# Will this change to a Trainium2 kernel pass its check?

The kernel runs 4 model parts in a row (aimv2, gmlpb, mamba370, rnnt) on the 8 cores of one Trainium2 chip. It is written with Tile and Bass and kept as a source tree under src/, which a build step joins into one file. The check builds it, runs it in the instruction-level simulator with the race detector on, and compares the outputs with a reference. The source before the change passes.

## The change

~~~diff
--- a/src/aimv2/attention.py
+++ b/src/aimv2/attention.py
@@ -7,6 +7,7 @@
 from src.common import vectors
 from src.common.dims import LN_EXP
 from src.common.feed import Feed, warm
+from src.common.flips import flip_out
 from src.common.section import finished, section
 from src.gmlpb.position import permute
 PIECES = (0, 0, 0, 3, 3, 3, 3, 3, 4, 4)
@@ -24,10 +25,12 @@
         qkv_weight(k, 0, w[0])
         norm.load(4)
         qkv_weight(k, 1, w[1])
-        warm(k, k.bank[7], 12)
-        gains(k, ga, k.bank[2])
+        view = gains(k, ga, k.bank[2])
+        warm(k, k.bank[7], 8)
         feed, scaled = Feed(), {}
         def between(i):
+            if i == 0:
+                flip_out(k, k["ga"][:].unsqueeze(1), *view)
             if i == 1:
                 scaled[0] = (k.dve, scale_weight(k, 0, w[0], nc.vector, k.dve))
             if i == 3:
@@ -58,7 +61,7 @@
         k.act.hold(nc.tensor)
         k.pe.hold(nc.gpsimd)
         permute(k)
-        k.stream.issue("down00")
+        k.stream.issue("wzv")
         attend.weights(0, 0)
         for b in range(3):
             for g in range(3):
--- a/src/aimv2/dense.py
+++ b/src/aimv2/dense.py
@@ -8,30 +8,39 @@
 from src.gmlpb.loads import constants
 from src.gmlpb.position import Turn
 from src.mamba370 import weights
-ISSUE = {1: "win2", 2: "down10", 3: "down12", 5: "wout1", 6: "wpg", 7: "mwo00"}
+ISSUE = {1: "down01", 2: "win1", 3: "win0", 5: "wout1", 6: "down11", 7: "down12"}
 def dense(k):
     nc = k.nc
     with section(k, "aimv2_dense"):
         rows = constants(k, k.io[0])
-        ready = k.act(nc.scalar.activation(k["hf"][:, 1:2], k["hdt"][:, 1:2], ACT.Exp))
+        k.act(nc.scalar.activation(k["hf"][:, 1:2], k["hdt"][:, 1:2], ACT.Exp))
         added, c = project(k)
-        k.stream.issue("down02")
+        k.stream.issue("wpg")
+        k.stream.take(nc.vector)
         turn = Turn(k)
         turn.tiles(k.bank[4:6])
         ready = norm(k, added, c)
         nc.scalar.preload_act_table_set(SILU)
         for _ in range(2):
             copied = turn.copy(nc.scalar, k.act)
-        ready = gate_up(k, ready, lambda g: k.stream.issue(ISSUE[g]) if g in ISSUE else None)
+        def behind(g):
+            if g in ISSUE:
+                k.stream.issue(ISSUE[g])
+            if g == 1:
+                weights.halves(k)
+            if 2 <= g <= 4:
+                weights.fold(k, g - 2)
+        ready = gate_up(k, ready, behind)
         nc.scalar.preload_act_table_set(LN_EXP)
         copied[0].hold(nc.tensor, copied[1])
-        ready = down_first(k, 0, k.bank[4], ready)
-        turn.tiles([k.bank[5], k.bank[7]])
-        warm(k, k.bank[3], 6)
-        ready = dense_in.norm_in(k, ready, [k.bank[6]])
+        k.dve.hold(nc.tensor, ready)
+        *_, ready = down_first(k, 0, k.bank[4])
+        turn.tiles([k.bank[b] for b in (5, 7, 3, 6)])
+        warm(k, k.bank[0], 4)
+        ready = dense_in.norm_in(k, ready, [k.bank[4]])
         nc.scalar.preload_act_table_set(GELU)
-        for _ in range(2):
-            copied = turn.copy(nc.scalar, k.act)
+        for engine, lane in ((nc.scalar, k.act), (nc.scalar, k.act), (nc.vector, k.dve), (nc.vector, k.dve)):
+            copied = turn.copy(engine, lane)
         k.io[0].hold(nc.tensor, rows)
         k.io[0].hold(nc.vector, rows)
         done = dense_in.second_half(k, ready, k.bank[0:3])
@@ -43,14 +52,15 @@
         nc.scalar.preload_act_table_set(GELU)
         banks = [k.bank[b] for b in (3, 6, 7, 5)]
         copied[0].hold(nc.tensor, copied[1])
+        k.act.hold(nc.tensor, done[0])
         counts = dense_in.first_half(k, banks)
         k.act.hold(nc.tensor, done[2])
-        turn.tiles(k.bank[0:3] + [k.bank[4]])
+        turn.tiles(k.bank[0:2])
         dense_in.gelu_first(k, counts, banks)
-        for _ in range(4):
+        for _ in range(2):
             turned = turn.copy(nc.vector, k.dve)
-        finished(k, "wposT", turned, (k.act, copied[1]))
-        finished(k, ["bank0", "bank1", "bank2"], turned, (k.pe, k.pe.n))
-        weights.halves(k)
-        weights.fold(k, 0)
+        k.stream.issue("mwo01")
+        last = warm(k, k.bank[4], 8)
+        finished(k, ["wposT", "bank0", "bank1"], turned, (k.pe, last))
+        finished(k, "bank2", (k.act, done[2]), (k.pe, last))
 
--- a/src/aimv2/down.py
+++ b/src/aimv2/down.py
@@ -1,27 +1,33 @@
 from src.common.dims import ABC, ALU, D
-def down_first(k, n, bank, ready=None, last_use=False):
+from src.common.section import finished
+def down_first(k, n, bank, between=1):
     nc, pe, dve = k.nc, k.pe, k.dve
-    if ready:
-        dve.hold(nc.tensor, ready)
     for f in range(22):
         k.stream.ready(nc.tensor, f"down{n}{f // 8}")
         last = nc.tensor.matmul(bank[0:ABC, :], k["hid"][:, f, 0:ABC], k[f"down{n}{f // 8}"][:, f % 8, :], start=f == 0, stop=f == 21)
-    c = pe(last)
-    for j in range(3):
-        k.stream.release(f"down{n}{j}", pe, c, last=last_use)
-    pe.hold(nc.vector, c)
-    cols = slice(512 * n, 512 * n + 512)
-    return dve(nc.vector.tensor_tensor(k["y0_0"][:, cols], bank[0:ABC, :], k["x1_0"][:, cols], ALU.add))
+        if f == 21:
+            c = pe(last)
+            for j in range(3):
+                k.stream.release(f"down{n}{j}", pe, c, last=False)
+            pe.hold(nc.vector, c)
+            cols = slice(512 * n, 512 * n + 512)
+            c = dve(nc.vector.tensor_tensor(k["y0_0"][:, cols], bank[0:ABC, :], k["x1_0"][:, cols], ALU.add))
+            finished(k, "y0_0", (dve, c))
+        if f % between == between - 1:
+            yield c if f == 21 else None
 def down_rest(k, bank):
     nc, pe, dve = k.nc, k.pe, k.dve
     for f in range(22):
         for n in range(2):
             k.stream.ready(nc.tensor, f"down{n}{f // 8}")
             last = nc.tensor.matmul(bank[D * n:D * n + D, :], k["hid"][:, f, ABC:ABC + D], k[f"down{n}{f // 8}"][:, f % 8, :], start=f == 0, stop=f == 21)
-    c = pe(last)
-    for n in range(2):
-        for j in range(3):
-            k.stream.release(f"down{n}{j}", pe, c)
-    pe.hold(nc.vector, c)
-    return dve(nc.vector.tensor_tensor(k["y0_1"][:], bank[:], k["x1_1"][:], ALU.add))
+        if f == 21:
+            c = pe(last)
+            for n in range(2):
+                for j in range(3):
+                    k.stream.release(f"down{n}{j}", pe, c)
+            pe.hold(nc.vector, c)
+            finished(k, "y0_1", (dve, dve(nc.vector.tensor_tensor(k["y0_1"][:], bank[:], k["x1_1"][:], ALU.add))))
+        if f % 2:
+            yield
 
--- a/src/aimv2/gate_up.py
+++ b/src/aimv2/gate_up.py
@@ -6,7 +6,7 @@
         name = f"{('gate', 'up')[which]}{f // 4}"
         return name, k[name][:, :, 128 * (f % 4):128 * (f % 4) + 128]
     return "gu5", k["gu5"][:, which, :, 128 * (f - 20):128 * (f - 20) + 128]
-def gate_up(k, ready, issue):
+def gate_up(k, ready, behind):
     nc, pe, act, dve = k.nc, k.pe, k.act, k.dve
     h2T, hid = k["h2T"], k["hid"]
     banks = Ring([(k.bank[2 * i], k.bank[2 * i + 1]) for i in range(2)])
@@ -38,6 +38,6 @@
         pe.hold(nc.vector, read[1])
         sg_read[g] = dve(nc.vector.tensor_tensor(hid[:, f0:f0 + cnt], sg[:, 0:cnt], view[1], ALU.mult))
         banks.give((act, c), (dve, sg_read[g]))
-        issue(g)
+        behind(g)
     return dve.n
 
--- a/src/aimv2/plan.py
+++ b/src/aimv2/plan.py
@@ -1,5 +1,5 @@
 from src.aimv2.config import DIM, T
-from src.common.arena import RECV
+from src.common.arena import EXTRA, RECV
 from src.common.arena import WORK as W
 from src.common.dims import ABC, BF16, D, F32, OWN
 XT, XN, PT = 5, 4, 8
@@ -21,8 +21,8 @@
     "nmb0": (W + 48128, [128, 512], BF16),
     "nmb1": (W + 49152, [128, 512], BF16),
     "mixn": (W + 50176, [128, 4, 128], BF16),
-    "send1a": (W + 51200, [128, 8, ABC], BF16),
-    "send1b": (W + 52736, [128, 8, D], BF16),
+    "send1a": (W + 57344, [128, 8, ABC], BF16),
+    "send1b": (EXTRA + 6144, [128, 8, D], BF16),
     "mx": (W + 53760, [128, 10, 4], F32),
     "nm": (W + 53920, [128, 10], F32),
     "rinv": (W + 53984, [128, 12], F32),
--- a/src/aimv2/qkv.py
+++ b/src/aimv2/qkv.py
@@ -1,11 +1,10 @@
 from src.aimv2.config import CHUNKS, VTILES
 from src.common.dims import ALU
-from src.common.flips import flip, flip_out
+from src.common.flips import flip
 def gains(k, lane, bank):
     k.pool(k.nc.gpsimd.memset(k["v"][:, :, 128:129], 1.0))
     lane.hold(k.nc.tensor)
-    view, c = flip(k, bank, k["garows"], 8, 1)
-    return flip_out(k, k["ga"][:].unsqueeze(1), view, c)
+    return flip(k, bank, k["garows"], 8, 1)
 def scale_weight(k, i, lane, engine, mine):
     lane.hold(engine)
     k.dve.hold(engine)
--- a/src/common/stream.py
+++ b/src/common/stream.py
@@ -2,38 +2,42 @@
 from src.common.lanes import Lane
 from src.common.section import finished
 class Stream:
-    def __init__(self, k, loads):
+    def __init__(self, k, loads, slots):
         self.k, self.loads, self.next = k, loads, 0
-        self.slot = [Lane(k.tc, f"slot{s}") for s in range(SLOTS)]
-        self.place = {load[0]: i for i, load in enumerate(loads)}
-        self.credit, self.arrival, self.freed = [()] * SLOTS, {}, set()
-        k.lanes += self.slot
-        k.loose |= set(self.slot)
+        self.lane = [Lane(k.tc, f"slot{s}") for s in range(SLOTS)]
+        self.slot = {load[0]: s for load, s in zip(loads, slots, strict=True)}
+        self.holder, self.freed = {}, set()
+        self.credit, self.arrival = {}, {}
+        k.lanes += self.lane
+        k.loose |= set(self.lane)
     def restart(self):
-        self.credit, self.arrival = [()] * SLOTS, {}
+        self.credit, self.arrival = {}, {}
+    def take(self, engine):
+        name, shape, _ = self.loads[self.next]
+        s = self.slot[name]
+        old = self.holder.get(s)
+        assert old is None or old in self.freed, f"{name} would overwrite {old}, which is still in use"
+        for lane, count in self.credit.pop(s, ()):
+            lane.hold(engine, count)
+        self.holder[s] = name
+        self.next += 1
+        return self.k.place(name, RING + SLOT * s, shape)
     def issue(self, upto):
         k = self.k
-        while self.next <= self.place[upto]:
-            name, shape, parts = self.loads[self.next]
-            s = self.next % SLOTS
-            old = self.loads[self.next - SLOTS][0] if self.next >= SLOTS else None
-            assert old is None or old in self.freed, f"{name} would overwrite {old}, which is still in use"
-            for lane, count in self.credit[s]:
-                lane.hold(k.nc.sync, count)
-            t = k.place(name, RING + SLOT * s, shape)
+        while upto not in self.holder.values() or self.holder[self.slot[upto]] != upto:
+            name, _, parts = self.loads[self.next]
+            t, lane = self.take(k.nc.sync), self.lane[self.slot[name]]
             for where, src in parts(k):
-                self.slot[s].dma(k.nc.sync.dma_start(out=t[where], in_=src))
-            self.arrival[name] = self.slot[s].n
-            self.credit[s] = ()
-            finished(k, name, (self.slot[s], self.slot[s].n))
-            self.next += 1
+                lane.dma(k.nc.sync.dma_start(out=t[where], in_=src))
+            self.arrival[name] = lane.n
+            finished(k, name, (lane, lane.n))
     def ready(self, engine, *names):
         for name in names:
             if name in self.arrival:
-                self.slot[self.place[name] % SLOTS].hold(engine, self.arrival[name])
+                self.lane[self.slot[name]].hold(engine, self.arrival[name])
     def release(self, name, lane, count, last=True):
-        s = self.place[name] % SLOTS
-        arrived = [(self.slot[s], self.arrival[name])] if name in self.arrival else []
+        s = self.slot[name]
+        arrived = [(self.lane[s], self.arrival[name])] if name in self.arrival else []
         finished(self.k, name, *arrived, (lane, count))
         if last:
             self.credit[s] = ((lane, count),)
--- a/src/gmlpb/dense_out.py
+++ b/src/gmlpb/dense_out.py
@@ -1,5 +1,5 @@
-from src.aimv2.down import down_rest
 from src.common.dims import ABC, ALU
+from src.common.feed import warm
 from src.common.section import finished, section
 from src.mamba370.own import norm_in
 from src.mamba370.weights import tap_diagonals
@@ -22,6 +22,6 @@
         c = dve(nc.vector.tensor_tensor(y[:], k.bank[5][0:ABC, :], k["y0_0"][:, 0:512], ALU.add))
         finished(k, "y1", (dve, c))
         finished(k, "send4", (dve, norm_in(k, c, k.bank[6])))
-        down_rest(k, k.bank[4])
+        warm(k, k.bank[4], 8)
         tap_diagonals(k)
 
--- a/src/gmlpb/spatial.py
+++ b/src/gmlpb/spatial.py
@@ -1,8 +1,7 @@
-from src.aimv2.down import down_first
 from src.common.dims import ABC
+from src.common.feed import warm
 from src.common.section import finished, section
 from src.gmlpb.config import TILE
-from src.mamba370.weights import fold
 def spatial(k):
     nc, pe = k.nc, k.pe
     with section(k, "gmlpb_spatial"):
@@ -22,7 +21,5 @@
         finished(k, "send3", copied[2], copied[3])
         for b in range(4):
             finished(k, f"bank{b}", (pe, pe.n), copied[b])
-        down_first(k, 1, k.bank[4])
-        fold(k, 1)
-        fold(k, 2)
+        warm(k, k.bank[4], 8)
 
--- a/src/main.py
+++ b/src/main.py
@@ -22,6 +22,6 @@
     }
 def tile_stack_aimv2_gmlpb_mamba370_rnnt_kernel(tc, ins, outs):
     k = Kit(tc, ins, outs, [CONSTS, VECTORS, AIMV2, GMLPB, MAMBA, RNNT])
-    k.stream = Stream(k, schedule.LOADS)
+    k.stream = Stream(k, schedule.LOADS, schedule.SLOT)
     schedule.run(k)
 
--- a/src/mamba370/loads.py
+++ b/src/mamba370/loads.py
@@ -9,6 +9,6 @@
             ((ALL, ALL, slice(256, 260)), k.ins["mamba370_w_dt"].rearrange("(k p) n -> p k n", p=128))]
 def _out(n, h):
     return lambda k: [(ALL, k.ins["mamba370_w_o"][1024 * h:1024 * h + 1024, 512 * n:512 * n + 512].rearrange("(k p) n -> p k n", p=128))]
-W_IN = [("wzv", [128, 2, 8, 256], _zv), ("wpg", [128, 8, 260], _pg)]
+W_IN = [("wzv", [128, 2, 8, 256], _zv), ("wpg", [128, 8, 260], _pg), ("wf", [128, 4, 772], None)]
 W_OUT = [[(f"mwo{n}{h}", [128, 8, 512], _out(n, h)) for h in range(2)] for n in range(2)]
 
--- a/src/mamba370/plan.py
+++ b/src/mamba370/plan.py
@@ -1,22 +1,21 @@
-from src.common.arena import RECV
+from src.common.arena import EXTRA, RECV
 from src.common.arena import WORK as W
 from src.common.dims import AB, BF16, CORES, F32
 from src.mamba370.config import DIM, T
 PLAN = {
-    "wf": (W + 6144, [128, 4, 772], BF16),
     "dtap": (W + 41728, [128, 16, 128], BF16),
     "hn": (W + 16896, [AB, 512], BF16),
     "mjunk": (W + 17920, [AB, 512], BF16),
     "send4": (W + 18944, [128, 4, AB], BF16),
     "mstats": (W + 64896, [128, 8], F32),
     "recv4": (RECV + 8704, [128, CORES, 4, AB], BF16),
-    "mhT": (W + 20480, [128, 4, T], BF16),
-    "pre": (W + 24576, [128, 4, 516], BF16),
-    "u": (W + 28704, [128, 4, T], BF16),
-    "zs": (W + 32800, [128, 2, T], BF16),
-    "xb": (W + 34848, [4, T], F32),
-    "ab": (W + 36896, [4, T], F32),
-    "dt": (W + 38944, [4, T], F32),
+    "mhT": (W + 20448, [128, 4, T], BF16),
+    "pre": (W + 24544, [128, 4, 516], BF16),
+    "u": (W + 28672, [128, 4, T], BF16),
+    "zs": (W + 9728, [128, 2, T], BF16),
+    "xb": (EXTRA, [4, T], F32),
+    "ab": (EXTRA + 2048, [4, T], F32),
+    "dt": (EXTRA + 4096, [4, T], F32),
     "run": (W + 47872, [4, T], F32),
     "th0": (W + 49920, [128, T], BF16),
     "th1": (W + 50944, [128, T], BF16),
@@ -29,9 +28,9 @@
     "fdo": (W + 57728, [128, 768], BF16),
     "dg": (W + 59264, [128, 4, 128], F32),
     **{f"ltd{i}": (W + 61312 + 1024 * i, [128, 4, 128], BF16) for i in range(2)},
-    **{f"lto{i}": (W + (63360 if i == 0 else 4096), [128, 768], BF16) for i in range(2)},
-    "mix": (W, [128, T], F32),
-    "send5": (W + 2048, [128, CORES, 2, AB], BF16),
+    **{f"lto{i}": (W + (63360 if i == 0 else 8192), [128, 768], BF16) for i in range(2)},
+    "mix": (W + 6144, [128, T], F32),
+    "send5": (EXTRA + 6144, [128, CORES, 2, AB], BF16),
     "recv5": (RECV + 12800, [128, CORES, 2, AB], BF16),
     "mg": (W + 24576, [128, 16, AB], BF16),
     "sq": (W + 26624, [128, 16, AB], BF16),
--- a/src/mamba370/sequence.py
+++ b/src/mamba370/sequence.py
@@ -1,4 +1,5 @@
-from src.common.dims import LN_EXP
+from src.aimv2.down import down_first, down_rest
+from src.common.feed import Feed
 from src.common.section import finished, section
 from src.mamba370 import link
 from src.mamba370.mix import Mix
@@ -12,7 +13,7 @@
             lane.hold(nc.tensor, c)
         ran = steps(k, p, k.bank[0])
         k.pe.hold(nc.sync)
-        k.stream.issue("rdn1")
+        k.stream.issue("rwo")
         nc.scalar.preload_act_table_set(EXP)
         p.tile(2, nc.scalar, k.act)
         p.tile(3, nc.vector, k.dve)
@@ -32,16 +33,21 @@
         mix.fade(0)
         mix.spread(1, ran)
         k.dve.hold(nc.tensor, got)
-        g0 = p.gate(0, k.bank[1])
+        p.gate(0, k.bank[1])
+        p.gate(1, k.bank[2])
+        k.stream.release("wf", k.pe, k.pe.n)
+        feed = Feed(down_first(k, 1, k.bank[7], 2), down_rest(k, k.bank[0]))
+        k.dve.hold(nc.tensor)
+        feed.take(3)
         for h in range(4):
             mix.product(h, vd)
+            feed.take(4)
             if h < 3:
                 mix.fade(h + 1)
                 if h < 2:
                     mix.spread(h + 2, ran)
-            if h == 0:
-                p.gate(1, k.bank[2])
             if h % 2:
                 end = mix.finish(h // 2)
         finished(k, "send5", (k.dve, end))
+        feed.drain()
 
--- a/src/rnnt/last.py
+++ b/src/rnnt/last.py
@@ -10,6 +10,7 @@
     nc = k.nc
     with section(k, "last"):
         rows = biases(k, k.io[2])
+        k.stream.issue("rdn1")
         padded = k.pool(nc.gpsimd.memset(k["trC"][:], 0.0))
         nc.scalar.preload_act_table_set(LN_EXP)
         gained, squared = own.gains_out(k)
--- a/src/schedule.py
+++ b/src/schedule.py
@@ -11,8 +11,16 @@
 from src.mamba370.sequence import sequence
 from src.rnnt.last import last
 from src.rnnt import loads as rnnt_loads
-LOADS = [*gmlpb_loads.POSITION, *aimv2_loads.FIRST, *aimv2_loads.DOWN[0], *gmlpb_loads.W_IN, *aimv2_loads.DOWN[1],
-         *gmlpb_loads.W_OUT, *mamba_loads.W_IN, *mamba_loads.W_OUT[0], *rnnt_loads.GATES, *mamba_loads.W_OUT[1], *rnnt_loads.DENSE]
+LOADS = [*gmlpb_loads.POSITION, *aimv2_loads.FIRST, *mamba_loads.W_IN, *aimv2_loads.DOWN[0], *gmlpb_loads.W_IN, *gmlpb_loads.W_OUT,
+         *aimv2_loads.DOWN[1], *mamba_loads.W_OUT[0], *rnnt_loads.GATES, *rnnt_loads.DENSE[:2], *mamba_loads.W_OUT[1], *rnnt_loads.DENSE[2:]]
+SLOT = [*range(14), 0,
+        1, 2, 3,
+        4, 5, 6,
+        7, 8, 9, 10, 11,
+        12, 13, 0,
+        1, 2,
+        7, 8, 9, 10,
+        11, 3, 4, 5, 6, 12, 13]
 def run(k):
     outs = k.outs
     consts.build(k)
~~~

## Review

The diff moves send1a to W + 57344 and send1b to EXTRA + 6144 in the src/aimv2/plan.py hunk. Which other tiles of this plan lie around W + 57344?

~~~text
$ cat -n src/aimv2/plan.py | sed -n '1,60p'
1	from src.aimv2.config import DIM, T
2	from src.common.arena import RECV
3	from src.common.arena import WORK as W
4	from src.common.dims import ABC, BF16, D, F32, OWN
5	XT, XN, PT = 5, 4, 8
6	PLAN = {
7	    "hT": (W, [128, 8, T], BF16),
8	    "wqkv": (W + 20480, [128, 8, 3, 128], BF16),
9	    "qT": (W + 26624, [128, T], BF16),
10	    "kT": (W + 29184, [128, T], BF16),
11	    "v": (W + 31744, [128, 10, 132], BF16),
12	    "garows": (W + 34400, [8, 128], BF16),
13	    "ga": (W + 34400 + 256, [128, 8], F32),
14	    "stats1": (W + 34688, [128, 2, 16], F32),
15	    "junk0": (W + 34816, [128, DIM], BF16),
16	    "junk1": (W + 36864, [128, DIM], BF16),
17	    **{f"xn{i}": (W + 38912 + 2048 * i, [128, DIM], BF16) for i in range(XN)},
18	    **{f"xt{i}": (W + 47104 + 2048 * i, [128, DIM], BF16) for i in range(XT)},
19	    **{f"pT{i}": (W + 38912 + 1024 * i, [128, 512], BF16) for i in range(PT)},
20	    "diag": (W + 47104, [128, 4, 128], BF16),
21	    "nmb0": (W + 48128, [128, 512], BF16),
22	    "nmb1": (W + 49152, [128, 512], BF16),
23	    "mixn": (W + 50176, [128, 4, 128], BF16),
24	    "send1a": (W + 51200, [128, 8, ABC], BF16),
25	    "send1b": (W + 52736, [128, 8, D], BF16),
26	    "mx": (W + 53760, [128, 10, 4], F32),
27	    "nm": (W + 53920, [128, 10], F32),
28	    "rinv": (W + 53984, [128, 12], F32),
29	    "recv1a": (RECV, [128, 8, ABC], BF16),
30	    "recv1b": (RECV + 1536, [128, 8, D], BF16),
31	    "x1_0": (W, [ABC, DIM], F32),
32	    "x1_1": (W + 4096, [128, 512], F32),
33	    "h2_0": (W + 6144, [ABC, DIM], BF16),
34	    "h2_1": (W + 8192, [128, 512], BF16),
35	    "h2T": (W + 9216, [128, 8, OWN], BF16),
36	    "y0_0": (W + 12352, [ABC, DIM], BF16),
37	    "y0_1": (W + 14400, [128, 512], BF16),
38	    "stats2": (W + 15424, [128, 16], F32),
39	    "hid": (W + 32768, [128, 22, OWN], BF16),
40	    "sg0": (W + 39808, [128, 3, OWN], BF16),
41	    "sg1": (W + 40768, [128, 3, OWN], BF16),
42	    "xo_0": (W + 59136, [ABC, DIM], BF16),
43	    "xo_1": (W + 61184, [128, 512], BF16),
44	    "gm_0": (W + 62208, [ABC, DIM], BF16),
45	    "gm_1": (W + 64256, [128, 512], BF16),
46	}
~~~

The plan places hid at W + 32768, x1_0 at W, x1_1 at W + 4096, y0_0 at W + 12352 and y0_1 at W + 14400; the diff moves down_first(1) and down_rest, which use them, into sequence. Which tiles of the mamba370 plan, old and moved, overlap these ranges or each other?

~~~text
$ cat -n src/mamba370/plan.py | sed -n '1,60p'
1	from src.common.arena import RECV
2	from src.common.arena import WORK as W
3	from src.common.dims import AB, BF16, CORES, F32
4	from src.mamba370.config import DIM, T
5	PLAN = {
6	    "wf": (W + 6144, [128, 4, 772], BF16),
7	    "dtap": (W + 41728, [128, 16, 128], BF16),
8	    "hn": (W + 16896, [AB, 512], BF16),
9	    "mjunk": (W + 17920, [AB, 512], BF16),
10	    "send4": (W + 18944, [128, 4, AB], BF16),
11	    "mstats": (W + 64896, [128, 8], F32),
12	    "recv4": (RECV + 8704, [128, CORES, 4, AB], BF16),
13	    "mhT": (W + 20480, [128, 4, T], BF16),
14	    "pre": (W + 24576, [128, 4, 516], BF16),
15	    "u": (W + 28704, [128, 4, T], BF16),
16	    "zs": (W + 32800, [128, 2, T], BF16),
17	    "xb": (W + 34848, [4, T], F32),
18	    "ab": (W + 36896, [4, T], F32),
19	    "dt": (W + 38944, [4, T], F32),
20	    "run": (W + 47872, [4, T], F32),
21	    "th0": (W + 49920, [128, T], BF16),
22	    "th1": (W + 50944, [128, T], BF16),
23	    "runc": (W + 51968, [128, 4, 4], F32),
24	    "dtc": (W + 52032, [128, 4, 4], F32),
25	    "vd": (W + 52096, [128, 4, 4, 64], BF16),
26	    "gtd": (W + 54144, [128, 4, 128], BF16),
27	    "gto": (W + 55168, [128, 768], BF16),
28	    "fdd": (W + 56704, [128, 4, 128], BF16),
29	    "fdo": (W + 57728, [128, 768], BF16),
30	    "dg": (W + 59264, [128, 4, 128], F32),
31	    **{f"ltd{i}": (W + 61312 + 1024 * i, [128, 4, 128], BF16) for i in range(2)},
32	    **{f"lto{i}": (W + (63360 if i == 0 else 4096), [128, 768], BF16) for i in range(2)},
33	    "mix": (W, [128, T], F32),
34	    "send5": (W + 2048, [128, CORES, 2, AB], BF16),
35	    "recv5": (RECV + 12800, [128, CORES, 2, AB], BF16),
36	    "mg": (W + 24576, [128, 16, AB], BF16),
37	    "sq": (W + 26624, [128, 16, AB], BF16),
38	    "y2": (W + 22528, [AB, DIM], BF16),
39	}
~~~

The aimv2 plan gave hid, x1 and y0 their offsets, while EXTRA and RECV come from src.common.arena. What sizes do EXTRA, RECV, WORK, RING and SLOT have, and which tiles in any plan are placed on EXTRA?

~~~text
$ grep -rnE '^(EXTRA|RECV|WORK|RING|SLOTS?|AB|ABC|D|OWN|T|DIM|CORES)\b.*=|^[A-Z, _]+ = .*[0-9]+$|EXTRA' src
src/aimv2/config.py:2:T, DIM, HID, HEADS = 1280, 1024, 2816, 8
src/aimv2/config.py:3:SCALE, EPS = 0.088388348, 1e-5
src/aimv2/config.py:4:TILES = 10
src/aimv2/plan.py:5:XT, XN, PT = 5, 4, 8
src/common/arena.py:3:KB = 1024
src/common/arena.py:5:CONST = 0
src/common/arena.py:6:RECV = 6 * KB
src/common/arena.py:7:WORK = 22 * KB
src/common/arena.py:8:RING = 86 * KB
src/common/arena.py:9:SLOT = 8 * KB
src/common/arena.py:10:SLOTS = 14
src/common/arena.py:11:EXTRA = RING + SLOT * SLOTS
src/common/dims.py:4:CORES = 8
src/common/dims.py:6:STEPS, SEQ = 10, 6
src/common/dims.py:7:A, B, C, D = 60, 4, 32, 64
src/common/dims.py:8:AB, ABC, OWN = A + B, A + B + C, A + B + C + D
src/common/vectors.py:6:ROWS = 72
src/gmlpb/config.py:1:T, DIM, HALF, TILE, TILES = 768, 512, 1536, 96, 16
src/gmlpb/plan.py:1:from src.common.arena import EXTRA, RECV
src/gmlpb/plan.py:5:WPP = [W + 12352, W + 13888, W + 16640, W + 18176, *(EXTRA + 1536 * i for i in range(4))]
src/mamba370/config.py:1:T, DIM, INNER, HEADS, HEAD = 512, 1024, 2048, 4, 64
src/mamba370/config.py:2:Z, VAL, PUT, GET, DT = 0, 256, 512, 640, 768
src/rnnt/config.py:1:DIM, GATES, MLP = 512, 1536, 2048
src/rnnt/config.py:2:EPS = 1e-5
src/rnnt/mlp.py:5:HALF = 30
~~~

WORK is 22 KB, RING 86 KB, EXTRA = RING + SLOT * SLOTS, and AB, ABC, OWN are 64, 96, 160. With T = 512, the moved u ends at W + 32768 where hid starts. Which gmlpb tiles overlap hid, x1_0, x1_1, y0_0, y0_1, send1a and send1b?

~~~text
$ cat -n src/gmlpb/plan.py | sed -n '1,50p'
1	from src.common.arena import EXTRA, RECV
2	from src.common.arena import WORK as W
3	from src.common.dims import ABC, BF16, CORES, F32
4	from src.gmlpb.config import DIM, HALF, T
5	WPP = [W + 12352, W + 13888, W + 16640, W + 18176, *(EXTRA + 1536 * i for i in range(4))]
6	PLAN = {
7	    **{f"wpp{i}": (WPP[i], [ABC, CORES, ABC], BF16) for i in range(8)},
8	    "y1": (W + 15552, [ABC, DIM], BF16),
9	    "wposT": (W + 20480, [ABC, CORES, T], BF16),
10	    "gs": (W + 41728, [ABC, HALF], BF16),
11	    "bs": (W + 44800, [ABC, HALF], BF16),
12	    "brow": (W + 47872, [128, HALF], BF16),
13	    "gxn": (W + 50976, [ABC, DIM], BF16),
14	    "ghT": (W + 52000, [128, 4, ABC], BF16),
15	    "gstats": (W + 52768, [ABC, 32], F32),
16	    "gv": (W + 52896, [ABC, HALF], F32),
17	    "send3": (W + 52896, [ABC, CORES, 2, ABC], BF16),
18	    "prod": (W + 55968, [ABC, 16, ABC], BF16),
19	    "gvn": (W + 59040, [ABC, HALF], BF16),
20	    "uT": (W + 62112, [ABC, 16, ABC], BF16),
21	    "recv2": (RECV + 2560, [ABC, CORES, 192], BF16),
22	    "recv3": (RECV + 5632, [ABC, CORES, 2, ABC], BF16),
23	}
~~~

The gmlpb plan puts wpp0 and wpp1 over y0_0 and y0_1 and wposT at W + 20480 to W + 32768, below hid. Hazards so far: y0 against wpp, longer hid and x1, the new SLOT list with wf taken in order, and PE generators. In which order does src/schedule.py run the sections that decide them?

~~~text
$ cat -n src/schedule.py | sed -n '1,60p'
1	from src.aimv2 import loads as aimv2_loads
2	from src.aimv2.attention import attention
3	from src.aimv2.dense import dense
4	from src.common import consts, exchange, outputs, vectors
5	from src.common.dims import AB, ABC
6	from src.common.section import section
7	from src.gmlpb import loads as gmlpb_loads
8	from src.gmlpb.dense_out import dense_out
9	from src.gmlpb.spatial import spatial
10	from src.mamba370 import loads as mamba_loads
11	from src.mamba370.sequence import sequence
12	from src.rnnt.last import last
13	from src.rnnt import loads as rnnt_loads
14	LOADS = [*gmlpb_loads.POSITION, *aimv2_loads.FIRST, *aimv2_loads.DOWN[0], *gmlpb_loads.W_IN, *aimv2_loads.DOWN[1],
15	         *gmlpb_loads.W_OUT, *mamba_loads.W_IN, *mamba_loads.W_OUT[0], *rnnt_loads.GATES, *mamba_loads.W_OUT[1], *rnnt_loads.DENSE]
16	def run(k):
17	    outs = k.outs
18	    consts.build(k)
19	    attention(k)
20	    turn = "R e S t -> S e R t"
21	    exchange.send(k, (k["recv1a"][:], k["send1a"][:], turn), (k["recv1b"][:], k["send1b"][:], turn))
22	    with section(k, "vectors"):
23	        vectors.turn(k, k.bank[4:6])
24	    dense(k)
25	    exchange.send(k, (k["recv2"][:], k["gvn"][:].rearrange("p (s f) -> p s f", s=8), "R t S f -> S t R f"))
26	    spatial(k)
27	    exchange.send(k, (k["recv3"][:], k["send3"][:], "R f S q t -> S f R q t"))
28	    dense_out(k)
29	    exchange.send(k, (k["recv4"][:], k["send4"][:], "R p q l -> S p R q l"))
30	    sequence(k)
31	    exchange.send(k, (k["recv5"][:], k["send5"][:], "R p S f l -> S p R f l"))
32	    last(k)
33	    first, rest, y1 = outputs.gather(k, ("y0_first", k["y0_0"][:]), ("y0_rest", k["y0_1"][:]), ("y1_all", k["y1"][:]))
34	    outputs.store(k, outs[0], first, ABC)
35	    outputs.store_last(k, outs[0], rest)
36	    outputs.store(k, outs[1], y1, ABC)
37	    y2, = outputs.gather(k, ("y2_all", k["y2"][:]))
38	    outputs.store(k, outs[2], y2, AB)
39	    outputs.store_halves(k, outs[3], outputs.gather_halves(k, k["y3"]))
~~~

schedule.py runs attention, dense, spatial, dense_out, sequence and last, with exchanges between, and outputs.gather reads y0_0 and y0_1 after last(k). The diff assigns 42 slots to LOADS by position and frees by name. Which names do the load lists hold in which order, and where in src are they issued, released, restarted or cached as wf?

~~~text
$ grep -rnE '^(POSITION|FIRST|DOWN|W_IN|W_OUT|GATES|DENSE) ?=|stream\.(issue|release|restart)|^ISSUE|\("(gate|up|gu5|wpos|win|wout|r[a-z]+)[0-9]?", \[|"wf"|f"(win|gate|up|wpos|wout)\{' src
src/aimv2/down.py:11:        k.stream.release(f"down{n}{j}", pe, c, last=last_use)
src/aimv2/down.py:24:            k.stream.release(f"down{n}{j}", pe, c)
src/aimv2/project.py:20:        k.stream.release(f"wo{j}", pe, c)
src/aimv2/dense.py:11:ISSUE = {1: "win2", 2: "down10", 3: "down12", 5: "wout1", 6: "wpg", 7: "mwo00"}
src/aimv2/dense.py:18:        k.stream.issue("down02")
src/aimv2/dense.py:25:        ready = gate_up(k, ready, lambda g: k.stream.issue(ISSUE[g]) if g in ISSUE else None)
src/aimv2/attention.py:47:        k.stream.issue("up4")
src/aimv2/attention.py:61:        k.stream.issue("down00")
src/aimv2/loads.py:11:FIRST = [(f"wo{j}", [128, 4, 1024], _cols("aimv2_w_o", 0, 1024, 512 * j, 512 * j + 512)) for j in range(2)]
src/aimv2/loads.py:14:FIRST += [("gu5", [128, 2, 8, 256], _two(2560, 256))]
src/aimv2/loads.py:15:DOWN = [[(f"down{n}{j}", [128, 8, 512], _down(n, j, cnt)) for j, cnt in enumerate((8, 8, 6))] for n in range(2)]
src/aimv2/gate_up.py:29:                        k.stream.release(name, pe, c)
src/common/section.py:6:    k.stream.restart()
src/common/vectors.py:5:FIRST = {"gmlpb_g_a0": 0, "gmlpb_b_a0": 4, "mamba370_g_a": 8, "mamba370_g_o": 16, "taps": 32, "rnnt_g_m": 48, "rnnt_b_m": 52, "rnnt_b_mup": 56}
src/gmlpb/dense_in.py:10:        out.append((f"win{f // 1024}", f % 1024, step))
src/gmlpb/dense_in.py:69:        k.stream.release(f"win{j}", pe, pe.n)
src/gmlpb/dense_out.py:14:            k.stream.ready(nc.tensor, f"wout{h}")
src/gmlpb/dense_out.py:16:                last = nc.tensor.matmul(k.bank[5][0:ABC, :], prod[:, u, :], k[f"wout{h}"][:, u % 8, :], start=u == 0, stop=False)
src/gmlpb/dense_out.py:20:            k.stream.release(f"wout{h}", pe, c)
src/gmlpb/loads.py:17:POSITION = [(f"wp{h}", [ABC, 4, T], _w_pos(h)) for h in range(2)]
src/gmlpb/loads.py:18:W_IN = [(f"win{j}", [128, 4, 1024], _w_in(j)) for j in (1, 2, 0)]
src/gmlpb/loads.py:19:W_OUT = [(f"wout{h}", [ABC, 8, DIM], _w_out(h)) for h in range(2)]
src/gmlpb/position.py:12:            k.stream.release(name, k.pool, c)
src/mamba370/project.py:20:            last = k.nc.tensor.matmul(bank[0:m, :], k["wf"][:, kt, lo:lo + m], k["mhT"][:, kt, :], start=kt == 0, stop=kt == 3)
src/mamba370/sequence.py:15:        k.stream.issue("rdn1")
src/mamba370/plan.py:6:    "wf": (W + 6144, [128, 4, 772], BF16),
src/mamba370/own.py:39:                k.stream.release(f"mwo{n}{h}", pe, c)
src/mamba370/weights.py:8:    nc, dve, wf, cols = k.nc, k.dve, k["wf"], column(k, "mamba370_g_a", 8)
src/mamba370/weights.py:18:    k.stream.release(name, dve, dve(last), last=part > 0)
src/mamba370/loads.py:12:W_IN = [("wzv", [128, 2, 8, 256], _zv), ("wpg", [128, 8, 260], _pg)]
src/mamba370/loads.py:13:W_OUT = [[(f"mwo{n}{h}", [128, 8, 512], _out(n, h)) for h in range(2)] for n in range(2)]
src/rnnt/drive.py:22:        k.stream.release(f"rin{h}", pe, c)
src/rnnt/loop.py:61:        k.stream.release(f"rback{h}", pe, pe.n)
src/rnnt/mlp.py:90:        k.stream.release(name, pe, c)
src/rnnt/loads.py:13:GATES = [(f"rin{h}", [128, 2, 3, 512], _gates("rnnt_w_in", h, [(0, 0, 3)])) for h in range(2)]
src/rnnt/loads.py:15:DENSE = [("rwo", [128, 4, 512], _plain("rnnt_w_o", 0, 512, 0, 512))]
~~~

Load order is wp0, wp1, wo0, wo1, ten middle entries likely gate and up, gu5, so wf lands in slot 3 after wo1 and down10 to down12 in 12, 13, 0; section.py line 6 calls restart, and the diff's k.stream.release of wf in sequence.py calls finished for it through Stream.release. How does a section order tiles and banks across its edge, with and without finished?

~~~text
$ cat -n src/common/section.py | sed -n '1,60p'
1	from contextlib import contextmanager
2	@contextmanager
3	def section(k, name):
4	    for lane in k.lanes:
5	        lane.restart()
6	    k.stream.restart()
7	    k.used, k.early, done = {}, {}, {}
8	    with k.tc.tile_critical(name=name, done=done):
9	        yield
10	        ends = [(lane, lane.n) for lane in k.lanes if lane.n and lane not in k.loose]
11	        for tensor_name, tensor in k.used.items():
12	            for lane, count in k.early.get(tensor_name, ends):
13	                done.setdefault((lane.sem, count), []).append(tensor[:])
14	        for lane in k.lanes:
15	            if lane.n:
16	                done.setdefault((lane.sem, lane.n), [])
17	    k.used = None
18	def finished(k, names, *at):
19	    for n in [names] if isinstance(names, str) else names:
20	        k.early[n] = at
~~~

section.py answers: a used tile ends at its finished entries, else at the last count of each lane outside k.loose. Open hazards are banks 0 and 7 for down_first and down_rest, PE waits in sequence, and wf release. In sequence.py, from the diff, which banks are still being read when bank 7 and bank 0 are taken, and what holds PE?

~~~text
$ cat -n src/mamba370/sequence.py | sed -n '1,60p'
1	from src.common.dims import LN_EXP
2	from src.common.section import finished, section
3	from src.mamba370 import link
4	from src.mamba370.mix import Mix
5	from src.mamba370.project import Project, in_order, steps
6	EXP = "exp_and_others"
7	def sequence(k):
8	    nc = k.nc
9	    with section(k, "mamba_sequence"):
10	        p = Project(k, k.bank[1:3], k.bank[3:5])
11	        for lane, c in in_order(k):
12	            lane.hold(nc.tensor, c)
13	        ran = steps(k, p, k.bank[0])
14	        k.pe.hold(nc.sync)
15	        k.stream.issue("rdn1")
16	        nc.scalar.preload_act_table_set(EXP)
17	        p.tile(2, nc.scalar, k.act)
18	        p.tile(3, nc.vector, k.dve)
19	        p.tile(0, nc.scalar, k.act)
20	        p.conv(2)
21	        cols = link.columns(k, ran, k.bank[0])
22	        p.tile(1, nc.scalar, k.act)
23	        p.conv(3)
24	        mix = Mix(k, k.bank[5:7], None)
25	        mix.spread(0, ran)
26	        p.conv(0)
27	        p.conv(1)
28	        got = link.links(k, p.u[3], [k.bank[1], k.bank[2], k.bank[0]])
29	        vd = link.values(k, p.u[1], k.bank[7])
30	        mix.acc = k.bank[3:5]
31	        k.dve.hold(nc.tensor, p.u[1])
32	        mix.fade(0)
33	        mix.spread(1, ran)
34	        k.dve.hold(nc.tensor, got)
35	        g0 = p.gate(0, k.bank[1])
36	        for h in range(4):
37	            mix.product(h, vd)
38	            if h < 3:
39	                mix.fade(h + 1)
40	                if h < 2:
41	                    mix.spread(h + 2, ran)
42	            if h == 0:
43	                p.gate(1, k.bank[2])
44	            if h % 2:
45	                end = mix.finish(h // 2)
46	        finished(k, "send5", (k.dve, end))
~~~

sequence.py lines 28 to 29 hand banks 1, 2, 0 to link.links and bank 7 to link.values; their readers are still open. The dense.py hunk moves halves and fold between gate_up groups. On which engines do halves and fold in mamba370/weights.py read wzv and wpg and write wf, and which waits do they issue?

~~~text
$ cat -n src/mamba370/weights.py | sed -n '1,45p'
1	from src.common.dims import ALU
2	from src.common.vectors import column
3	def halves(k):
4	    taps = column(k, "taps", 16)
5	    k.dve(k.nc.vector.tensor_scalar(taps, taps, 0.5, None, ALU.mult))
6	    k.dve(k.nc.vector.tensor_scalar(k["ghalf"][:], column(k, "mamba370_g_a", 8)[:, 4:8], 0.5, None, ALU.mult))
7	def fold(k, part):
8	    nc, dve, wf, cols = k.nc, k.dve, k["wf"], column(k, "mamba370_g_a", 8)
9	    name, src, n = ("wpg", k["wpg"], 260) if part == 2 else ("wzv", k["wzv"][:, part], 256)
10	    k.stream.ready(nc.vector, name)
11	    lo, g, half = 256 * part, k["ghalf"][:] if part == 0 else cols[:, 4:8], (0.5, ALU.mult) if part == 0 else (None,)
12	    for kt in range(4):
13	        last = nc.vector.tensor_scalar(wf[:, kt, lo:lo + n], src[:, kt, 0:n], cols[:, kt:kt + 1], half[0], ALU.mult, *half[1:])
14	    dve(last)
15	    dve.hold(nc.vector)
16	    for kt in range(4):
17	        last = nc.vector.scalar_tensor_tensor(wf[:, kt, lo:lo + n], src[:, kt + 4, 0:n], g[:, kt:kt + 1], wf[:, kt, lo:lo + n], ALU.mult, ALU.add)
18	    k.stream.release(name, dve, dve(last), last=part > 0)
19	def tap_diagonals(k):
20	    nc = k.nc
21	    for j in range(16):
22	        last = nc.vector.tensor_scalar(k["dtap"][:, j, :], k["ident"][:], column(k, "taps", 16)[:, j:j + 1], None, ALU.mult)
23	    k.dve(last)
~~~

halves and fold run on nc.vector: line 10 calls stream.ready for wzv or wpg, lines 14 to 15 order ghalf and wf, line 18 releases wzv after part 1 and wpg after part 2. Next, from sequence.py lines 21, 28 and 29: which engines read bank 0 and bank 7 in src/mamba370/link.py, and does the latest dve count cover them?

~~~text
$ cat -n src/mamba370/link.py | sed -n '1,70p'
1	from src.common.dims import ALU, BF16
2	from src.mamba370.config import BEHIND, T
3	def columns(k, ready, bank):
4	    nc, pe, dve = k.nc, k.pe, k.dve
5	    dve.hold(nc.tensor, ready)
6	    for r in range(4):
7	        for i, src in enumerate(("run", "dt")):
8	            last = nc.tensor.transpose(bank[:, 16 * i + 4 * r:16 * i + 4 * r + 4], k[src][:, 128 * r:128 * r + 128], k["identf"][0:4, 0:4])
9	    pe.hold(nc.vector, pe(last))
10	    dve(nc.vector.tensor_scalar(k["runc"][:], bank[:, 0:16].rearrange("p (r h) -> p r h", r=4), -1.0, None, ALU.mult))
11	    return dve(nc.vector.tensor_copy(k["dtc"][:], bank[:, 16:32].rearrange("p (r h) -> p r h", r=4)))
12	def values(k, ready, bank):
13	    nc, pe, dve = k.nc, k.pe, k.dve
14	    dve.hold(nc.tensor, ready)
15	    ps = bank[:].bitcast(BF16)
16	    for r in range(4):
17	        for f in range(2):
18	            last = nc.tensor.transpose(ps[:, 256 * r + 128 * f:256 * r + 128 * f + 128], k["u"][:, f, 128 * r:128 * r + 128], k["ident"][:])
19	    pe.hold(nc.vector, pe(last))
20	    dve.hold(nc.vector)
21	    dt = k["dtc"][:].rearrange("p r h -> p (r h)").unsqueeze(2).to_broadcast([128, 16, 64])
22	    return dve(nc.vector.tensor_tensor(k["vd"][:].rearrange("p r h e -> p (r h) e"), ps.rearrange("p (g e) -> p g e", e=64), dt, ALU.mult))
23	def links(k, ready, banks):
24	    nc, pe, dve, act = k.nc, k.pe, k.dve, k.act
25	    dve.hold(nc.tensor, ready)
26	    places = ((banks[0], 0), (banks[1], 0), (banks[2], 0), (banks[1], 384))
27	    counts = {}
28	    for a in (0, 2, 1, 3):
29	        bank, at = places[a]
30	        t0 = 128 * a
31	        counts[a] = pe(nc.tensor.matmul(bank[:, at:at + T - t0], k["u"][:, 2, t0:t0 + 128], k["u"][:, 3, t0:T], start=True, stop=True))
32	    for a in (0, 2, 1, 3):
33	        bank, at = places[a]
34	        pe.hold(nc.vector, counts[3] if a == 1 else counts[a])
35	        if a < 3:
36	            lo, n = BEHIND[a]
37	            dve(nc.vector.tensor_copy(k["gto"][:, lo:lo + n], bank[:, at + 128:at + 128 + n]))
38	        last = dve(nc.vector.tensor_tensor(k["gtd"][:, a, :], bank[:, at:at + 128], k["causal"][:], ALU.mult))
39	    return last
~~~

link.py shows that nc.vector alone reads banks 0 and 7 there, at lines 10, 11, 22 and 37 to 38, so the added dve hold on PE covers them. The attention.py hunk delays flip_out to between(0) and keeps its source in bank 2. Does anything at attention.py reuse bank 2 before that, and does ga come before every scale_weight?

~~~text
$ cat -n src/aimv2/attention.py | sed -n '1,75p'
1	from src.aimv2.attend import Attend
2	from src.aimv2.loads import own_rows, qkv_weight
3	from src.aimv2.norm import Norm
4	from src.aimv2.plan import XT
5	from src.aimv2.qkv import gains, project, scale_weight, values
6	from src.aimv2.scores import Scores
7	from src.common import vectors
8	from src.common.dims import LN_EXP
9	from src.common.feed import Feed, warm
10	from src.common.section import finished, section
11	from src.gmlpb.position import permute
12	PIECES = (0, 0, 0, 3, 3, 3, 3, 3, 4, 4)
13	def attention(k):
14	    nc = k.nc
15	    with section(k, "aimv2_attention"):
16	        norm = Norm(k, k.bank[0:2])
17	        nc.scalar.preload_act_table_set(LN_EXP)
18	        norm.load(0)
19	        ga, w = k.io[XT], k.io[XT + 1:]
20	        ga.dma(nc.sync.dma_start(out=k["garows"][:], in_=k.ins["aimv2_g_a"].rearrange("(k p) -> k p", p=128)))
21	        norm.load(1)
22	        norm.load(2)
23	        norm.load(3)
24	        qkv_weight(k, 0, w[0])
25	        norm.load(4)
26	        qkv_weight(k, 1, w[1])
27	        warm(k, k.bank[7], 12)
28	        gains(k, ga, k.bank[2])
29	        feed, scaled = Feed(), {}
30	        def between(i):
31	            if i == 1:
32	                scaled[0] = (k.dve, scale_weight(k, 0, w[0], nc.vector, k.dve))
33	            if i == 3:
34	                scaled[1] = (k.dve, scale_weight(k, 1, w[1], nc.vector, k.dve))
35	                qkv_weight(k, 2, w[2])
36	                scaled[2] = (k.pool, scale_weight(k, 2, w[2], nc.gpsimd, k.pool))
37	                feed.add(project(k, 0, 0, norm, k.bank[2], scaled[0]), project(k, 1, 0, norm, k.bank[3], scaled[1]))
38	            if i == 6:
39	                feed.add(values(k, 0, norm, k.bank[4], scaled[2]))
40	            if i == 7:
41	                feed.add(project(k, 0, 1, norm, k.bank[2], scaled[0]), project(k, 1, 1, norm, k.bank[3], scaled[1]))
42	            feed.take(PIECES[i])
43	        norm.run(between)
44	        own = own_rows(k, k.io[XT + 4])
45	        k.pool.hold(nc.gpsimd, k.pool(nc.gpsimd.memset(k["h0"][:], 0.0)))
46	        rows = vectors.load(k, k.io[XT + 5])
47	        k.stream.issue("up4")
48	        feed.add(project(k, 0, 2, norm, k.bank[2], scaled[0]), project(k, 1, 2, norm, k.bank[3], scaled[1]))
49	        feed.drain()
50	        k.act.hold(nc.tensor)
51	        k.dve.hold(nc.tensor)
52	        scores = Scores(k, k.bank[0:2])
53	        attend = Attend(k, scores, [k.bank[b] for b in (2, 3, 6, 7)], k.bank[4:6])
54	        feed.add(values(k, 1, norm, k.bank[5], scaled[2]), values(k, 2, norm, k.bank[4], scaled[2]))
55	        while feed.take():
56	            scores.step(2, 0)
57	        scores.step(12, 0)
58	        k.act.hold(nc.tensor)
59	        k.pe.hold(nc.gpsimd)
60	        permute(k)
61	        k.stream.issue("down00")
62	        attend.weights(0, 0)
63	        for b in range(3):
64	            for g in range(3):
65	                if g < 2:
66	                    attend.weights(b, g + 1)
67	                elif b < 2:
68	                    attend.weights(b + 1, 0)
69	                if g == 0 and b:
70	                    placed = attend.place(b - 1)
71	                attend.products(b, g, lambda r: scores.step(1 + r % 2, b + 1))
72	            attend.normalize(b)
73	        end = attend.place(2)
74	        finished(k, "send1a", (k.dve, placed))
75	        finished(k, "send1b", (k.dve, end))
~~~

attention.py starts bank 2's project at i == 3 with scaled[0] from i == 1, and flip_out now precedes both. Line 45 fills h0 in the same section as send1a. Where is h0 placed, which plans have tiles near the ranges of send1a, hid, x1 and y0, does arena.py state a size above EXTRA, and does warm return a count?

~~~text
$ grep -rnE '"h0":|KB|def warm|\(W(, | \+ ([0-5]?[0-9]{1,3}|1[2-5][0-9]{3}|3[3-9][0-9]{3}|5[5-8][0-9]{3}),)|return k\.pe\(|return pe\(' src
src/aimv2/plan.py:7:    "hT": (W, [128, 8, T], BF16),
src/aimv2/plan.py:12:    "garows": (W + 34400, [8, 128], BF16),
src/aimv2/plan.py:14:    "stats1": (W + 34688, [128, 2, 16], F32),
src/aimv2/plan.py:15:    "junk0": (W + 34816, [128, DIM], BF16),
src/aimv2/plan.py:16:    "junk1": (W + 36864, [128, DIM], BF16),
src/aimv2/plan.py:31:    "x1_0": (W, [ABC, DIM], F32),
src/aimv2/plan.py:32:    "x1_1": (W + 4096, [128, 512], F32),
src/aimv2/plan.py:36:    "y0_0": (W + 12352, [ABC, DIM], BF16),
src/aimv2/plan.py:37:    "y0_1": (W + 14400, [128, 512], BF16),
src/aimv2/plan.py:38:    "stats2": (W + 15424, [128, 16], F32),
src/aimv2/plan.py:40:    "sg0": (W + 39808, [128, 3, OWN], BF16),
src/common/arena.py:3:KB = 1024
src/common/arena.py:4:TOTAL = 206 * KB
src/common/arena.py:6:RECV = 6 * KB
src/common/arena.py:7:WORK = 22 * KB
src/common/arena.py:8:RING = 86 * KB
src/common/arena.py:9:SLOT = 8 * KB
src/common/feed.py:20:def warm(k, bank, n, columns=512):
src/common/feed.py:23:    return k.pe(last)
src/common/vectors.py:15:    "h0": (CONST + 4384, [128, 128], BF16),
src/gmlpb/plan.py:8:    "y1": (W + 15552, [ABC, DIM], BF16),
src/gmlpb/plan.py:18:    "prod": (W + 55968, [ABC, 16, ABC], BF16),
src/mamba370/project.py:21:        return k.pe(last)
src/mamba370/plan.py:17:    "xb": (W + 34848, [4, T], F32),
src/mamba370/plan.py:18:    "ab": (W + 36896, [4, T], F32),
src/mamba370/plan.py:19:    "dt": (W + 38944, [4, T], F32),
src/mamba370/plan.py:27:    "gto": (W + 55168, [128, 768], BF16),
src/mamba370/plan.py:28:    "fdd": (W + 56704, [128, 4, 128], BF16),
src/mamba370/plan.py:29:    "fdo": (W + 57728, [128, 768], BF16),
src/mamba370/plan.py:33:    "mix": (W, [128, T], F32),
src/mamba370/plan.py:34:    "send5": (W + 2048, [128, CORES, 2, AB], BF16),
src/rnnt/mlp.py:16:    return k.pe(last)
src/rnnt/plan.py:6:    "rxT": (W, [128, 4, A], BF16),
src/rnnt/plan.py:7:    "drive": (W + 512, [A, 3, DIM], BF16),
src/rnnt/plan.py:8:    "trT": (W + 3584, [128, STEPS + 1, 128], BF16),
src/rnnt/plan.py:13:    "trC": (W + 34048, [128, 4, 64], BF16),
src/rnnt/plan.py:16:    "x3": (W + 34560, [128, 2, 128], F32),
src/rnnt/plan.py:17:    "rhn": (W + 35584, [128, 2, 128], BF16),
src/rnnt/plan.py:18:    "rhT": (W + 36096, [128, 4, 64], BF16),
src/rnnt/plan.py:19:    "rtmp": (W + 36608, [128, 4, 64], F32),
(42 lines in all)
~~~

The last result shows warm returning k.pe(last), h0 at CONST + 4384 and TOTAL at 206 KB, so EXTRA + 8192 is exactly the limit; rnnt tiles on x1 and hid appear in its plan. Bodies of turn.copy, dense_in and mix.finish were not read and stay open.

## Verdict

1. The change delays down_first(1) and down_rest to sequence, moves wf to ring slot 3, and moves tiles, among them those of the mamba370 plan that lay on hid and x1.
2. Memory: u ends at W + 28672 + 4096 = W + 32768, where hid starts; mix starts at W + 6144, where x1_1 ends; zs ends at W + 9728 + 2048 = W + 11776, below y0_0. send5 ends at EXTRA + 8192, which is 206 KB, equal to TOTAL (arena.py:4). Closed for these tiles.
3. Ring: wf takes slot 3 from wo1, released in project.py:20, and take holds nc.vector on that credit. halves and fold run on nc.vector (weights.py:5-18); wzv and wpg are released before mwo00 and mwo01 reuse slots 1 and 2.
4. Banks 0 and 7: link.py reads them on nc.vector (10, 11, 22, 37, 38); k.dve.hold(nc.tensor) precedes the feed. Closed for link.py; it waits on work emitted earlier, so no cycle is seen.
5. ga: flip_out in between(0) precedes scale_weight and the bank 2 project (attention.py:31-37). Closed.
6. The heaviest risk is dense's early ends for wposT and banks 0 to 2. The pe count follows holds on done[0] and done[2], which likely cover the act copies; dense_in and turn.copy were not read, so this stays open, as does mix.finish after the earlier gate(1). Both are weighed as likely safe.

Forecast: passes.

## The check

~~~text
tile_stack_aimv2_gmlpb_mamba370_rnnt.py: 50 modules, 1828 lines
Relative error of output 0 in the simulator: 3.386e-03
Relative error of output 1 in the simulator: 5.304e-03
Relative error of output 2 in the simulator: 7.123e-03
Relative error of output 3 in the simulator: 8.392e-03
1 passed
~~~

## What the pass rests on

The check passed with four outputs within 8.4e-03. The added k.dve.hold(nc.tensor) in sequence.py makes PE wait for the read of bank 7 in link.values before down_first writes that bank. Which lines now stand on PE between link.values and that hold, in the changed src/mamba370/sequence.py?

~~~text
$ cat -n src/mamba370/sequence.py | sed -n '8,53p'
8	def sequence(k):
9	    nc = k.nc
10	    with section(k, "mamba_sequence"):
11	        p = Project(k, k.bank[1:3], k.bank[3:5])
12	        for lane, c in in_order(k):
13	            lane.hold(nc.tensor, c)
14	        ran = steps(k, p, k.bank[0])
15	        k.pe.hold(nc.sync)
16	        k.stream.issue("rwo")
17	        nc.scalar.preload_act_table_set(EXP)
18	        p.tile(2, nc.scalar, k.act)
19	        p.tile(3, nc.vector, k.dve)
20	        p.tile(0, nc.scalar, k.act)
21	        p.conv(2)
22	        cols = link.columns(k, ran, k.bank[0])
23	        p.tile(1, nc.scalar, k.act)
24	        p.conv(3)
25	        mix = Mix(k, k.bank[5:7], None)
26	        mix.spread(0, ran)
27	        p.conv(0)
28	        p.conv(1)
29	        got = link.links(k, p.u[3], [k.bank[1], k.bank[2], k.bank[0]])
30	        vd = link.values(k, p.u[1], k.bank[7])
31	        mix.acc = k.bank[3:5]
32	        k.dve.hold(nc.tensor, p.u[1])
33	        mix.fade(0)
34	        mix.spread(1, ran)
35	        k.dve.hold(nc.tensor, got)
36	        p.gate(0, k.bank[1])
37	        p.gate(1, k.bank[2])
38	        k.stream.release("wf", k.pe, k.pe.n)
39	        feed = Feed(down_first(k, 1, k.bank[7], 2), down_rest(k, k.bank[0]))
40	        k.dve.hold(nc.tensor)
41	        feed.take(3)
42	        for h in range(4):
43	            mix.product(h, vd)
44	            feed.take(4)
45	            if h < 3:
46	                mix.fade(h + 1)
47	                if h < 2:
48	                    mix.spread(h + 2, ran)
49	            if h % 2:
50	                end = mix.finish(h // 2)
51	        finished(k, "send5", (k.dve, end))
52	        feed.drain()
~~~

The link.values count stands after got, so p.gate and mix.spread(1, ran) are the PE work left before the feed. Does the gate in src/mamba370/project.py hold PE on a dve count, and which engines read bank 1 and bank 2 and write zs?

~~~text
$ cat -n src/mamba370/project.py | sed -n '1,80p'
1	from src.common.dims import A, AB, ACT, ALU, CORES, STEPS
2	from src.common.lanes import Ring
3	from src.mamba370.config import DT, T, VAL, Z
4	def in_order(k):
5	    nc, recv, hT = k.nc, k["recv4"], k["mhT"]
6	    k.pool(nc.gpsimd.memset(k["pre"][:, :, 0:4], 0.0))
7	    ready = []
8	    for t, (engine, lane) in enumerate(((nc.vector, k.dve), (nc.scalar, k.act), (nc.vector, k.dve), (nc.gpsimd, k.pool))):
9	        copy = engine.copy if engine is nc.scalar else engine.tensor_copy
10	        ready.append((lane, lane(copy(hT[:, t, 0:480].rearrange("p (i c j) -> p i c j", i=STEPS, c=CORES), recv[:, :, t, 0:A].rearrange("p c (i j) -> p i c j", i=STEPS)))))
11	    ready.append((k.dve, k.dve(nc.vector.tensor_copy(hT[:, :, 480:512].rearrange("p k (c j) -> p k c j", c=CORES), recv[:, :, :, A:AB].rearrange("p c k j -> p k c j")))))
12	    return ready
13	class Project:
14	    def __init__(self, k, banks, conv_banks):
15	        self.k, self.ring, self.conv_ring, self.evac, self.turned = k, Ring(banks), Ring(conv_banks), {}, 0
16	        self.u, self.last = {}, {}
17	    def dense(self, bank, lo, m):
18	        k = self.k
19	        for kt in range(4):
20	            last = k.nc.tensor.matmul(bank[0:m, :], k["wf"][:, kt, lo:lo + m], k["mhT"][:, kt, :], start=kt == 0, stop=kt == 3)
21	        return k.pe(last)
22	    def tile(self, f, engine, lane):
23	        k, bank = self.k, self.ring.take(self.k.nc.tensor)
24	        c = self.dense(bank, VAL + 128 * f, 128)
25	        k.pe.hold(engine, c)
26	        copy = engine.copy if engine is k.nc.scalar else engine.tensor_copy
27	        n = lane(copy(k["pre"][:, f, 4:516], bank[:]))
28	        self.ring.give((lane, n))
29	        self.evac[f] = (lane, n)
30	    def conv(self, f):
31	        k, nc, bank = self.k, self.k.nc, self.conv_ring.take(self.k.nc.tensor)
32	        lane, n = self.evac[f]
33	        lane.hold(nc.tensor, n)
34	        for j in range(4):
35	            last = nc.tensor.matmul(bank[:], k["dtap"][:, 4 * f + j, :], k["pre"][:, f, 1 + j:513 + j], start=j == 0, stop=j == 3)
36	        self.u[f] = self.silu(k["u"][:, f, :], bank, k.pe(last))
37	        self.conv_ring.give((k.dve, self.u[f]))
38	    def gate(self, f, bank):
39	        c = self.dense(bank, Z + 128 * f, 128)
40	        return self.silu(self.k["zs"][:, f, :], bank, c)
41	    def silu(self, out, bank, ready):
42	        k, th = self.k, self.k[f"th{self.turned % 2}"]
43	        k.pe.hold(k.nc.scalar, ready)
44	        k.dve.hold(k.nc.scalar, self.last.get(self.turned % 2, 0))
45	        c = k.act(k.nc.scalar.activation(th[:], bank[:], ACT.Tanh))
46	        k.act.hold(k.nc.vector, c)
47	        self.last[self.turned % 2] = n = k.dve(k.nc.vector.scalar_tensor_tensor(out, th[:], 1.0, bank[:], ALU.add, ALU.mult))
48	        self.turned += 1
49	        return n
50	def steps(k, project, bank):
51	    nc, act, dve, pe = k.nc, k.act, k.dve, k.pe
52	    hf, xb, ab, dt, run = (k[n] for n in ("hf", "xb", "ab", "dt", "run"))
53	    pe.hold(nc.vector, project.dense(bank, DT, 4))
54	    c = dve(nc.vector.tensor_scalar(xb[:], bank[0:4, :], hf[:, 0:1], None, ALU.add))
55	    dve.hold(nc.scalar, c)
56	    act(nc.scalar.activation(ab[:], xb[:], ACT.Abs))
57	    act.hold(nc.scalar)
58	    act(nc.scalar.activation(ab[:], ab[:], ACT.Exp, scale=-1.0))
59	    act.hold(nc.scalar)
60	    c = act(nc.scalar.activation(ab[:], ab[:], ACT.Ln, bias=1.0))
61	    act.hold(nc.vector, c)
62	    dve(nc.vector.scalar_tensor_tensor(dt[:], xb[:], 0.0, ab[:], ALU.max, ALU.add))
63	    dve.hold(nc.vector)
64	    dve(nc.vector.tensor_scalar(xb[:], dt[:], hf[:, 1:2], -1.0, ALU.mult, ALU.mult))
65	    dve.hold(nc.vector)
66	    return dve(nc.vector.tensor_tensor_scan(run[:], k["ones"][0:4, 0:1].to_broadcast([4, T]), xb[:], 0.0, ALU.mult, ALU.add))
~~~

Bank 7 is passed to link.values and then to down_first; mix.fade and mix.spread are called in between. Which dve counts do spread, fade and product in src/mamba370/mix.py make PE wait on, and could one of them cover the read of bank 7 without the added hold?

~~~text
$ cat -n src/mamba370/mix.py | sed -n '1,80p'
1	from src.common.dims import A, AB, ACT, ALU, CORES, STEPS
2	from src.common.lanes import Ring
3	from src.mamba370.config import BEHIND, HEAD
4	class Mix:
5	    def __init__(self, k, banks, acc):
6	        self.k, self.ring, self.acc = k, Ring(banks), acc
7	        self.scaled, self.read, self.exp, self.freed, self.out = {}, {}, {}, 0, {}
8	    def spread(self, h, ready):
9	        k, nc = self.k, self.k.nc
10	        bank = self.ring.take(nc.tensor)
11	        k.dve.hold(nc.tensor, ready)
12	        c = k.pe(nc.tensor.matmul(bank[:], k["identf"][0:4, h:h + 1].to_broadcast([4, 128]), k["run"][:], start=True, stop=True))
13	        self.scaled[h] = (bank, c)
14	    def fade(self, h):
15	        k, nc, rc = self.k, self.k.nc, self.k["runc"]
16	        bank, c = self.scaled[h]
17	        k.pe.hold(nc.vector, c)
18	        if h:
19	            k.act.hold(nc.vector, self.exp[h - 1][0])
20	        for a in range(4):
21	            last = nc.vector.tensor_scalar(k["dg"][:, a, :], bank[:, 128 * a:128 * a + 128], rc[:, a, h:h + 1], 0.0, ALU.add, ALU.min)
22	        n = k.dve(last)
23	        k.pe.hold(nc.scalar, c)
24	        k.dve.hold(nc.scalar, n)
25	        diag = k.act(nc.scalar.activation(k["fdd"][:], k["dg"][:], ACT.Exp))
26	        for a, (lo, cols) in enumerate(BEHIND):
27	            last = nc.scalar.activation(k["fdo"][:, lo:lo + cols], bank[:, 128 * a + 128:512], ACT.Exp, bias=rc[:, a, h:h + 1])
28	        self.exp[h] = (diag, k.act(last))
29	        self.ring.give((k.act, self.exp[h][1]))
30	        i = h % 2
31	        k.act.hold(nc.vector, diag)
32	        if h > 1:
33	            k.pe.hold(nc.vector, self.read[h - 2])
34	        k.dve(nc.vector.tensor_tensor(k[f"ltd{i}"][:], k["fdd"][:], k["gtd"][:], ALU.mult))
35	        k.act.hold(nc.vector, self.exp[h][1])
36	        self.freed = k.dve(nc.vector.tensor_tensor(k[f"lto{i}"][:], k["fdo"][:], k["gto"][:], ALU.mult))
37	    def product(self, h, ready):
38	        k, nc, i = self.k, self.k.nc, h % 2
39	        out = self.acc[h // 2][HEAD * i:HEAD * i + HEAD, :]
40	        k.dve.hold(nc.tensor, max(self.freed, ready))
41	        for a in range(4):
42	            last = nc.tensor.matmul(out[:, 128 * a:128 * a + 128], k["vd"][:, a, h, :], k[f"ltd{i}"][:, a, :], start=a == 0, stop=False, skip_group_check=True)
43	            if a < 3:
44	                lo, cols = BEHIND[a]
45	                last = nc.tensor.matmul(out[:, 128 * a + 128:512], k["vd"][:, a, h, :], k[f"lto{i}"][:, lo:lo + cols], start=False, stop=a == 2, skip_group_check=True)
46	        self.read[h] = k.pe(last)
47	    def finish(self, f):
48	        k, nc, mix, send, zs = self.k, self.k.nc, self.k["mix"], self.k["send5"], self.k["zs"]
49	        k.pe.hold(nc.vector, self.read[2 * f + 1])
50	        k.dve(nc.vector.scalar_tensor_tensor(mix[:], k["u"][:, f, :], k["skip"][:, f:f + 1], self.acc[f][:], ALU.mult, ALU.add))
51	        k.dve.hold(nc.vector)
52	        view = lambda t: t.rearrange("p (i c j) -> p c i j", i=STEPS, c=CORES)
53	        k.dve(nc.vector.tensor_tensor(send[:, :, f, 0:A].rearrange("p c (i j) -> p c i j", i=STEPS), view(mix[:, 0:480]), view(zs[:, f, 0:480]), ALU.mult))
54	        view = lambda t: t.rearrange("p (c j) -> p c j", c=CORES)
55	        return k.dve(nc.vector.tensor_tensor(send[:, :, f, A:AB], view(mix[:, 480:512]), view(zs[:, f, 480:512]), ALU.mult))
~~~

mix.py and project.py show no PE wait on dve between the hold on got (sequence.py line 35) and line 40: gates wait for nothing on PE, and product(0) comes after feed.take(3). Which class names of the race detector does lib/concourse show?

~~~text
$ grep -rnE 'RaceCondition|race.?detect|happens.?before|vector.?clock' lib/concourse
(library or docs, not printed)
~~~

The grep showed the class names RaceCondition and, as a subclass of it, PsumBankConflict in lib/concourse/race_detector.pyi; its lines did not settle whether ordering or simulated time decides. The question for this run is whether the check fails when line 40 of sequence.py, the dve hold on PE, is taken away alone.

k.dve.hold(nc.tensor) at sequence.py line 40 makes PE wait for every dve count so far before down_first writes bank 7. link.values reads bank 7 on nc.vector (link.py line 22) after the links count got, so the hold on got at line 35 does not cover that read. The two gates take no dve wait on PE, and product(0), which waits for vd, comes after feed.take(3). Without the hold, the matmuls of down_first into bank 7 that feed.take(3) issues are unordered with the read in link.values, a data race on PSUM.

~~~diff
--- a/src/mamba370/sequence.py
+++ b/src/mamba370/sequence.py
@@ -37,7 +37,6 @@
         p.gate(1, k.bank[2])
         k.stream.release("wf", k.pe, k.pe.n)
         feed = Feed(down_first(k, 1, k.bank[7], 2), down_rest(k, k.bank[0]))
-        k.dve.hold(nc.tensor)
         feed.take(3)
         for h in range(4):
             mix.product(h, vd)
~~~

The check likely fails in the run with a RaceCondition on bank 7, between a PE matmul of down_first (down.py) and the nc.vector tensor_tensor read of link.values (link.py line 22); the build should succeed.

~~~text
tile_stack_aimv2_gmlpb_mamba370_rnnt.py: 50 modules, 1827 lines
E   concourse.bass_interp.WorkerRaceCondition: Worker process crashed during simulation: 1 (exit code 1), 2 (exit code 1), 3 (exit code 1), 4 (exit code 1), 5 (exit code 1), 6 (exit code 1), 7 (exit code 1), 8 (exit code 1)
E   Worker 1 raised bass_rust.PsumBankConflict: PSUM bank conflict (core 0): PE WRITE(bank7) and the earlier DVE READ(bank7) both use PSUM bank 7, partitions 0-31, and nothing orders them: the earlier instruction is DVE instruction #217 and engine PE is only synchronized with DVE instructions through #216. Two engines may not access one 2048-byte PSUM bank within the same 32-partition quadrant at the same time, reads included and whether or not their bytes overlap (here partitions 0-127 on DVE and 0-95 on PE): the bank is one single-ported RAM per partition and the hardware does not arbitrate. On trn2 the NEFF runs to completion and NRT reports TRAINIUM_NC_ERROR_TYPE_PSUM_COLLISION (NRT_EXEC_COMPLETED_WITH_ERR, code 1004), a colliding read can return corrupted data and a colliding Activation or DVE write is mostly dropped; measured for every pairing of a PE write, an Activation read or write and a DVE read or write in one block, clean across quadrants and across banks. Order the two with a semaphore wait, or put them on different banks. (neuron-cc's scheduler fences such pairs, in a 
E   Prior Instruction I-2430 : DVE TensorTensor wait:S[dve]>=149 out=[dt.bfloat16@timed_kernel/vd_2429_set:[[1024, 128], [1, 1024]]] in=[dt.bfloat16@bank7_set:[[1024, 128], [1, 1024]], dt.float32@timed_kernel/dtc_2361_set:[[16, 128], [1, 16], [0, 64]]] op=AluOpType.mult  update:S[dve]++1 layer=timed_kernel
E   Current Instruction I-2468 :  PE Matmult wait:S[slot12]>=32 out=[dt.float32@bank7_set:[[512, 96], [1, 512]]] in=[dt.bfloat16@timed_kernel/down10_1770_set:[[4096, 128], [1, 512]], dt.bfloat16@timed_kernel/hid_1324_set:[[3520, 128], [1, 96]]] start_tensor_calc=True stop_tensor_calc=False tile_size=(128, 128) tile_position=(0, 0)  layer=timed_kernel
E   Prior READ AP: PhysicalAccessPattern(ap=[[1024, 128], [1, 1024]], offset=0, dtype=dt.bfloat16, dynamic_ap_info=None, memref='bank7', memsetref='bank7_set', shape_register=None, bass_ap=None)
E   Current WRITE AP: PhysicalAccessPattern(ap=[[512, 96], [1, 512]], offset=0, dtype=dt.float32, dynamic_ap_info=None, memref='bank7', memsetref='bank7_set', shape_register=None, bass_ap=None)
E   Prior Instruction Traceback:
E     File "test_sim_stack_aimv2_gmlpb_mamba370_rnnt.py", line 1161, in test_tile_stack_aimv2_gmlpb_mamba370_rnnt
E       _rtest()
E     File "test_sim_stack_aimv2_gmlpb_mamba370_rnnt.py", line 867, in test_tile_stack_aimv2_gmlpb_mamba370_rnnt
E       _ret = tile_stack_aimv2_gmlpb_mamba370_rnnt_kernel(tc, ins, outs)
E     File "src/main.py:26, in tile_stack_aimv2_gmlpb_mamba370_rnnt_kernel
E       schedule__run(k)
E     File "src/schedule.py:38, in schedule__run
E       mamba370_sequence__sequence(k)
E     File "src/mamba370/sequence.py:30, in mamba370_sequence__sequence
E       vd = mamba370_link__values(k, p.u[1], k.bank[7])
E     File "src/mamba370/link.py:22, in mamba370_link__values
E       return dve(nc.vector.tensor_tensor(k["vd"][:].rearrange("p r h e -> p (r h) e"), ps.rearrange("p (g e) -> p g e", e=64), dt, common_dims__ALU.mult))
E   Current Instruction Traceback:
E     File "test_sim_stack_aimv2_gmlpb_mamba370_rnnt.py", line 1161, in test_tile_stack_aimv2_gmlpb_mamba370_rnnt
E       _rtest()
E     File "test_sim_stack_aimv2_gmlpb_mamba370_rnnt.py", line 867, in test_tile_stack_aimv2_gmlpb_mamba370_rnnt
E       _ret = tile_stack_aimv2_gmlpb_mamba370_rnnt_kernel(tc, ins, outs)
E     File "src/main.py:26, in tile_stack_aimv2_gmlpb_mamba370_rnnt_kernel
E       schedule__run(k)
E     File "src/schedule.py:38, in schedule__run
E       mamba370_sequence__sequence(k)
E     File "src/mamba370/sequence.py:40, in mamba370_sequence__sequence
E       feed.take(3)
E     File "src/common/feed.py:10, in take
E       next(self.queue[0])
E     File "src/aimv2/down.py:7, in aimv2_down__down_first
E       last = nc.tensor.matmul(bank[0:common_dims__ABC, :], k["hid"][:, f, 0:common_dims__ABC], k[f"down{n}{f // 8}"][:, f % 8, :], start=f == 0, stop=f == 21)
E   (The other workers' errors are in this exception's `raised`, and on stderr.)
1 failed
~~~

## Why

In src/mamba370/sequence.py, k.dve.hold(nc.tensor) before feed.take(3) makes PE wait for the dve count reached so far. That count includes the DVE read of bank 7 in link.values (link.py line 22), which follows the count got that PE already waited on. With that hold alone removed, the run failed with PsumBankConflict: down_first's matmul into bank 7 was not ordered with DVE instruction #217, since PE was synchronized with DVE only through #216. With it, the check passed. The DVE reads of bank 0 in link.py are within got; the runs do not isolate the moved tiles, the SLOT list, wf's slot or dense's early ends.

In these runs, PE's reuse of bank 7 after link.values failed when its waits stopped one DVE instruction short of that read, and held when the awaited count included it.

Read before the verdict: src/aimv2/plan.py:1-60, src/mamba370/plan.py:1-60, src/gmlpb/plan.py:1-50, src/schedule.py:1-60, src/common/section.py:1-60, src/mamba370/sequence.py:1-60, src/mamba370/weights.py:1-45, src/mamba370/link.py:1-70, src/aimv2/attention.py:1-75.
